# Will this change to a Trainium2 kernel pass its check?

The kernel runs 3 model parts in a row (gte, moonl, ernie) on the 8 cores of one Trainium2 chip. It is written with Tile and Bass and kept as a source tree under src/, which a build step joins into one file. The check builds it, runs it in the instruction-level simulator with the race detector on, and compares the outputs with a reference. The source before the change passes.

## The change

~~~diff
--- a/src/common/warm.py
+++ b/src/common/warm.py
@@ -1,5 +1,5 @@
 from src.common.isa import spread
 def keep(k, n, bank):
-    for _ in range(n):
+    for _ in range(n + 1):
         k.nc.tensor.matmul(k.bank.f32(bank, 512).rearrange("p (x n) -> p x n", x=4), k.c.ones[:], spread(k.c.ones[:], 1, 4), start=True, stop=True)
 
~~~

## Review

The change raises the number of matmuls in keep of src/common/warm.py from n to n + 1, each writing a PSUM bank given by the caller. Which lines of src/ call keep or import it, and with which bank and count?

~~~text
$ grep -rnE 'keep\(|warm|\bkeep\b' src
src/gte/turn.py:3:from src.common import warm
src/gte/turn.py:26:        warm.keep(k, WARM[n], 5)
src/gte/mlp.py:1:from src.common import exchange, mlp, norms, warm
src/gte/mlp.py:22:    warm.keep(k, 6, 1)
src/gte/oproj.py:1:from src.common import exchange, norms, warm
src/gte/oproj.py:13:    warm.keep(k, 6, 5)
src/gte/oproj.py:22:    warm.keep(k, 2, 5)
src/gte/oproj.py:30:    warm.keep(k, 7, 5)
src/moonl/inp.py:1:from src.common import warm
src/moonl/inp.py:21:    warm.keep(k, 5, 7)
src/moonl/oproj.py:1:from src.common import exchange, warm
src/moonl/oproj.py:15:    warm.keep(k, 6, 5)
src/moonl/oproj.py:20:    warm.keep(k, 2, 5)
src/moonl/oproj.py:26:    warm.keep(k, 4, 5)
src/moonl/oproj.py:28:    warm.keep(k, 7, 5)
src/schedule.py:3:from src.common import exchange, warm
src/schedule.py:86:    warm.keep(k, 6, 7)
src/common/warm.py:2:def keep(k, n, bank):
src/common/norms.py:1:from src.common import warm
src/common/norms.py:16:    warm.keep(k, 3, idle)
src/common/norms.py:19:    warm.keep(k, 4, idle)
~~~

The last result listed the callers: banks 5, 7, 1 and the parameter idle in src/common/norms.py, with counts 2 to 7 and WARM[n]. In src/gte/turn.py, which banks are live around the call of keep on line 26, and on what does the engine wait?

~~~text
$ cat -n src/gte/turn.py | sed -n '1,80p'
1	from src.common.isa import ALU, spread
2	from src.common.stream import landed
3	from src.common import warm
4	from src.gte.loads import ORDER
5	WARM = (2, 2, 1, 0, 0)
6	def place(engine_copy, dst, src, tile):
7	    for part in range(2):
8	        col = (128 * tile - 128 + 64 * part) % 640
9	        out = dst[:, :, col : col + 64].rearrange("p t (r j) -> p t r j", r=8)
10	        last = engine_copy(out, src[:, :, 64 * part : 64 * part + 64].rearrange("p t (j r) -> p t r j", r=8))
11	    return last
12	def x_bank(k, n):
13	    return k.bank.all[:, 1024 * (n % 2) : 1024 * (n % 2) + 1024].rearrange("p (b n) -> p b n", b=2)[:, :, 0:384].rearrange("p b (t n) -> p b t n", t=3)
14	def table_bank(k, j):
15	    return k.bank.bf(2 + j, 640)
16	def pe(k, tiles):
17	    pe, g, s = k.nc.tensor, k.g, k.s
18	    pe.wait_ge(s.boot, 17)
19	    for n in tiles:
20	        landed(k, pe, f"x{ORDER[n]}")
21	        if n >= 2:
22	            pe.wait_ge(s.xt_a if n % 2 else s.xt_d, n // 2)
23	        for t in range(6):
24	            last = pe.matmul(x_bank(k, n)[:, t // 3, t % 3, :], g.x[:, ORDER[n], t::6], k.c.id[:], start=True, stop=True)
25	        last.then_inc(s.xp, 1)
26	        warm.keep(k, WARM[n], 5)
27	def pe_biases(k):
28	    pe, s = k.nc.tensor, k.s
29	    pe.wait_ge(s.par_in, 64)
30	    for part in range(2):
31	        last = pe.transpose(k.bank.bf(4, 2, at=2 * part), k.c.b_rows[:, 128 * part : 128 * part + 128], k.c.id[:2, :2])
32	    last.then_inc(s.csp, 1)
33	def pe_tables(k):
34	    pe, g, s = k.nc.tensor, k.g, k.s
35	    pe.wait_ge(s.xt_a, 2)
36	    pe.wait_ge(s.cs4, 3)
37	    for j in range(2):
38	        for tile in range(5):
39	            last = pe.transpose(table_bank(k, j)[:, 128 * tile : 128 * tile + 128], g.cs4[:, tile, j, :], k.c.id[:])
40	        last.then_inc(s.csp, 1)
41	def pe_own(k):
42	    pe, g, s = k.nc.tensor, k.g, k.s
43	    landed(k, pe, "xo")
44	    pe.wait_ge(s.dg, 8)
45	    for t in range(6):
46	        last = pe.transpose(k.bank.bf(1, 480)[:, 80 * t : 80 * t + 80], g.xo[:, t * 128 : t * 128 + 128], k.c.id[:80, :80])
47	    last.then_inc(s.own, 1)
48	def evacuate(k, engine_copy, engine, n, sem):
49	    engine.wait_ge(k.s.xp, n + 1)
50	    for b in range(2):
51	        last = place(engine_copy, k.g.xT[:, 3 * b : 3 * b + 3], x_bank(k, n)[:, b], ORDER[n])
52	    last.then_inc(sem, 1)
53	def table(k, engine_copy, engine, j, dst):
54	    engine.wait_ge(k.s.csp, j + 2)
55	    for tile in range(5):
56	        last = place(engine_copy, dst[:].unsqueeze(1), table_bank(k, j)[:, 128 * tile : 128 * tile + 128].unsqueeze(1), tile)
57	    last.then_inc(k.s.tab, 1)
58	def dve(k):
59	    nc, c, s = k.nc, k.c, k.s
60	    nc.vector.wait_ge(s.boot, 16)
61	    nc.vector.tensor_copy(c.id[:], c.id_f[:]).then_inc(s.boot, 1)
62	    for j in range(2):
63	        for q in range(4):
64	            nc.vector.memset(c.pick[32 * q : 32 * q + 32, j : j + 1], float(q % 2 == j))
65	    for n in (0, 2):
66	        evacuate(k, nc.vector.tensor_copy, nc.vector, n, s.xt_d)
67	    nc.vector.wait_ge(s.csp, 1)
68	    nc.vector.tensor_copy(c.qkb[:], k.bank.bf(4, 4)).then_inc(s.par, 1)
69	    evacuate(k, nc.vector.tensor_copy, nc.vector, 4, s.xt_d)
70	    table(k, nc.vector.tensor_copy, nc.vector, 0, k.g.cosT)
71	def act(k):
72	    nc, s = k.nc, k.s
73	    for n in (1, 3):
74	        evacuate(k, nc.scalar.copy, nc.scalar, n, s.xt_a)
75	    table(k, nc.scalar.copy, nc.scalar, 1, k.g.sinT)
76	def act_own(k):
77	    k.nc.scalar.wait_ge(k.s.own, 1)
78	    k.nc.scalar.copy(k.g.xoT[:].rearrange("p t n -> p (t n)"), k.bank.bf(1, 480)).then_inc(k.s.own, 1)
79	def pool(k):
80	    nc, g, s = k.nc, k.g, k.s
~~~

The definition of the bank object was not in the printed lines. Which files outside gte and moonl define it, that is, where do f32, bf and all of the PSUM banks get their memory?

~~~text
$ grep -rnE 'def (f32|bf|all|__getattr__)|Bank|psum|PSUM|ones' src
src/gte/mlp.py:36:    mlp.sum_dve(k, g.x1[:].rearrange("p t n -> p (t n)"), g.psum, g.u[:], (s.xp1_1, s.xp1_2, s.xp1_3), 0)
src/gte/mlp.py:44:        exchange.to_die(k, [(x, g.psum[:, x - 1], g.part[:, x - 1], arrived)], s.s_part)
src/gte/attn.py:27:        return nc.tensor.matmul(st, k.c.ones[:], diag[:, 320 * h : 320 * h + 320], start=False, stop=True)
src/gte/attn.py:41:    k.nc.tensor.wait_ge(k.s.ones, 2)
src/gte/plan.py:21:    ("psum", (P, 3, 480), BF), ("u", (P, 480), F32), ("mT", (P, 6, 80), BF),
src/gte/qkv.py:39:            pe.matmul(v_bank(k, i)[:, j], k.c.ones[0:1, :], g.bv[:], start=True, stop=False)
src/gte/qkv.py:51:    act.wait_ge(s.ones, 2)
src/gte/qkv.py:90:    k.nc.gpsimd.memset(g.v[:, :, :, 64:65], 1.0).then_inc(k.s.ones, 1)
src/ernie/mlp.py:41:    k.nc.gpsimd.memset(k.e.x2A[:, 1:8, :], 0.0).then_inc(k.s.ones, 1)
src/ernie/mlp.py:42:    k.nc.gpsimd.memset(k.e.parts[:, 1:8, :], 0.0).then_inc(k.s.ones, 1)
src/ernie/mlp.py:43:    k.nc.gpsimd.wait_ge(k.s.ones, 7)
src/ernie/attn.py:26:        pe.matmul(bank(k, part), k.c.ones[:COLS, :], spread(e.dg[:], 1, n), start=False, stop=True, skip_group_check=True).then_inc(s.emp, 1)
src/ernie/attn.py:27:    pe.matmul(new, k.c.ones[:COLS, :], e.dg[:], start=False, stop=True, skip_group_check=True).then_inc(s.emp, 1)
src/ernie/attn.py:31:        last = pe.matmul(k.bank.f32(0, COLS), k.c.ones[:], e.pT[:, t, :], start=t == 0, stop=t == NK - 1)
src/ernie/qkv.py:17:        last = pe.matmul(k.bank.f32(0, 6).rearrange("p (s n) -> p s n", s=2), k.c.ones[:], e.esq[:, :, t, :], start=t == 0, stop=t == 7)
src/ernie/oproj.py:19:        last = pe.matmul(k.bank.f32(3, 3), k.c.ones[:], e.esq2[:, t, :], start=t == 0, stop=t == 7)
src/moonl/attn.py:21:        return nc.tensor.matmul(st, k.c.ones[:], diag, start=False, stop=True)
src/moonl/attn.py:42:    pe.wait_ge(s.ones, 5)
src/moonl/lift.py:41:    pool.memset(m.mv[:, :, :, 64:65], 1.0).then_inc(s.ones, 1)
src/moonl/lift.py:42:    pool.wait_ge(s.ones, 3)
src/moonl/lift.py:44:        pool.memset(t[96:128], 0.0).then_inc(s.ones, 1)
src/moonl/lift.py:45:    pool.wait_ge(s.ones, 5)
src/schedule.py:85:    k.nc.tensor.wait_ge(k.s.ones, 1)
src/schedule.py:161:    k = SimpleNamespace(tc=tc, nc=nc, ins=ins, outs=outs, s=sems.make(tc), bank=arena.Banks(nc), tables=consts.tables(nc))
src/common/params.py:9:        last = pe.matmul(k.bank.f32(3, 1, at=j), c.ecs_rep[0:1, j].rearrange("p e x -> p (e x)"), c.ones[0:1, 0:1], start=True, stop=True)
src/common/warm.py:4:        k.nc.tensor.matmul(k.bank.f32(bank, 512).rearrange("p (x n) -> p x n", x=4), k.c.ones[:], spread(k.c.ones[:], 1, 4), start=True, stop=True)
src/common/arena.py:21:class Banks:
src/common/arena.py:23:        self.all = nc.alloc_psum_tensor("banks", [P, 8 * BANK], F32)
src/common/arena.py:24:    def f32(self, bank, cols, rows=(0, P), at=0):
src/common/arena.py:26:    def bf(self, bank, cols, rows=(0, P), at=0):
src/common/consts.py:11:    ("id_f", (P, P), F32), ("id", (P, P), BF), ("ones", (P, P), BF), ("mask_f", (P, P), F32), ("mask", (P, P), BF), ("swap_f", (P, P), F32),
src/common/consts.py:30:    nc.scalar.wait_ge(s.ones, 1)
src/common/consts.py:50:    nc.gpsimd.memset(c.ones[:], 1.0).then_inc(s.ones, 1)
src/common/exchange.py:10:    k.nc.gpsimd.wait_ge(k.s.ones, 2)
src/common/sems.py:4:    "boot", "prm", "par_in", "par", "cs4", "wh", "xp", "xt_d", "xt_a", "csp", "tab", "own", "ones", "pcp", "pcd",
src/common/norms.py:4:def colsum(nc, out, ones, src, tiles):
src/common/norms.py:6:        last = nc.tensor.matmul(out, ones, src[:, t, :], start=j == 0, stop=j == len(tiles) - 1)
src/common/norms.py:13:def ln_pe(k, ln, rms, zb, sq, psum, idle):
src/common/norms.py:18:    colsum(nc, psum[0], k.c.ones[:], zb, tiles).then_inc(s.ns, 1)
src/common/norms.py:21:    colsum(nc, psum[1], k.c.ones[:], sq, tiles).then_inc(s.ns, 1)
(48 lines in all)
~~~

The call on line 86 of src/schedule.py uses bank 7 with count 6. What stands in lines 1 to 80 of that file?

~~~text
$ cat -n src/schedule.py | sed -n '1,80p'
1	from types import SimpleNamespace
2	from src.common import arena, attention, consts, params, sems, stream
3	from src.common import exchange, warm
4	from src.common.exchange import FIRST_GOT, SENT
5	from src.ernie import attn as e_attn
6	from src.ernie import keys as e_keys
7	from src.ernie import loads as e_loads
8	from src.ernie import mlp as e_mlp
9	from src.ernie import oproj as e_oproj
10	from src.ernie import plan as e_plan
11	from src.ernie import qkv as e_qkv
12	from src.gte import attn as g_attn
13	from src.gte import loads as g_loads
14	from src.gte import mlp as g_mlp
15	from src.gte import oproj as g_oproj
16	from src.gte import plan as g_plan
17	from src.gte import qkv as g_qkv
18	from src.gte import rows as g_rows
19	from src.gte import turn as g_turn
20	from src.moonl import attn as m_attn
21	from src.moonl import inp as m_inp
22	from src.moonl import lift as m_lift
23	from src.moonl import loads as m_loads
24	from src.moonl import mlp as m_mlp
25	from src.moonl import oproj as m_oproj
26	from src.moonl import plan as m_plan
27	from src.moonl import proj as m_proj
28	from src.moonl import reorder as m_reorder
29	from src.moonl import rows as m_rows
30	def loads(k):
31	    s, gate = k.s, stream.gate
32	    values = e_loads.values(k)
33	    items = g_loads.own(k) + g_loads.up_w(k) + g_loads.down_w(k) + m_loads.queries(k)
34	    items += [gate(s.s_mix, 2 * SENT)] + m_loads.latent(k)
35	    items += [gate(s.s_x1, 3 * SENT)] + m_loads.out_w(k) + m_loads.gate_up_w(k)
36	    items += [gate(s.s_part, 3 * SENT), gate(s.dn, 4)] + e_loads.keys(k)
37	    items += [gate(s.s_lat, 4 * SENT)] + m_loads.down_w(k) + e_loads.small(k) + e_loads.gate_w(k)
38	    items += [gate(s.s_mmix, SENT)] + values
39	    items += [gate(s.s_h2, 3 * SENT)] + e_loads.queries(k)
40	    items += [gate(s.kev_a, 8), gate(s.kev_d, 9)] + e_loads.out_w(k)
41	    items += [gate(s.s_mpart, 3 * SENT), gate(s.s_y, SENT)] + e_loads.up_w(k)
42	    return items
43	def sp(k):
44	    nc, s = k.nc, k.s
45	    first = g_loads.inputs(k) + g_loads.out_w(k) + g_loads.gate_w(k)
46	    stream.issue(k, first, window=sems.RING)
47	    k.pid = nc.sync.partition_id()
48	    rest = loads(k)
49	    k.at = stream.places(first + rest)
50	    stream.issue(k, rest, len(first))
51	    for arrived, n, done in ((s.l0, 2, s.done0), (s.l1, 4, s.done1)):
52	        nc.sync.wait_ge(s.rw, n)
53	        nc.sync.wait_ge(arrived, FIRST_GOT)
54	        nc.sync.nop().then_inc(done, 1)
55	def pool(k):
56	    nc, s = k.nc, k.s
57	    consts.pool(k)
58	    g_qkv.pool_fill(k)
59	    g_qkv.pool(k, k.g.wkh, k.g.wk, "wk")
60	    g_turn.pool(k)
61	    g_qkv.pool(k, k.g.wqh, k.g.wq, "wq")
62	    exchange.hello(k)
63	    consts.pool_loads(k)
64	    attention.pool(k, k.ga)
65	    g_attn.pool(k)
66	    g_oproj.pool(k)
67	    m_reorder.pool(k)
68	    g_mlp.pool(k)
69	    m_inp.pool(k)
70	    m_proj.pool(k)
71	    m_lift.pool(k)
72	    g_rows.pool(k)
73	    attention.pool(k, k.ma)
74	    e_mlp.clear(k)
75	    m_attn.pool(k)
76	    m_oproj.pool(k)
77	    m_mlp.pool(k)
78	    m_rows.pool(k)
79	    e_oproj.pool(k)
80	    e_mlp.pool(k)
~~~

Line 5 of turn.py gives WARM 0 for n = 3 and 4, so keep issued nothing there before; the change issues one write to bank 5. The printed lines of schedule.py did not show line 86. In what order does the tensor engine run the stages from line 81 on, and which follow the tiles 3 and 4?

~~~text
$ cat -n src/schedule.py | sed -n '81,160p'
81	    for sem, sends in ((s.s_mpart, 3), (s.s_y, 1), (s.sent, 7)):
82	        nc.gpsimd.wait_ge(sem, sends * SENT)
83	def pe(k):
84	    k.pid_pe = k.nc.tensor.partition_id()
85	    k.nc.tensor.wait_ge(k.s.ones, 1)
86	    warm.keep(k, 6, 7)
87	    g_turn.pe(k, (0, 1, 2))
88	    g_turn.pe_biases(k)
89	    g_qkv.pe(k, 0)
90	    g_turn.pe(k, (3, 4))
91	    g_turn.pe_tables(k)
92	    g_qkv.pe(k, 1)
93	    g_qkv.pe(k, 2)
94	    g_qkv.pe_values(k)
95	    g_attn.pe(k, k.ga)
96	    g_turn.pe_own(k)
97	    params.pe(k)
98	    g_oproj.pe(k)
99	    g_mlp.pe(k)
100	    m_inp.pe(k)
101	    m_proj.pe(k)
102	    g_rows.pe(k)
103	    e_keys.pe(k)
104	    m_lift.pe(k)
105	    m_attn.pe(k, k.ma)
106	    m_oproj.pe(k)
107	    m_mlp.pe(k)
108	    m_rows.pe(k)
109	    e_qkv.pe(k)
110	    e_attn.pe(k)
111	    e_oproj.pe(k)
112	    e_mlp.pe(k)
113	    e_mlp.finish_pe(k)
114	def act(k):
115	    consts.act_loads(k)
116	    k.nc.scalar.preload_act_table_set("natural_log_exp_and_others")
117	    g_turn.act(k)
118	    g_qkv.act(k)
119	    attention.act(k, k.ga)
120	    g_turn.act_own(k)
121	    g_oproj.act(k)
122	    g_mlp.act(k)
123	    m_inp.act(k)
124	    m_proj.act(k)
125	    e_keys.act(k)
126	    m_lift.act(k)
127	    attention.act(k, k.ma)
128	    m_oproj.act(k)
129	    m_mlp.act(k)
130	    m_rows.act(k)
131	    e_qkv.act(k)
132	    e_attn.act(k)
133	    e_oproj.act(k)
134	    e_mlp.act(k)
135	    e_mlp.finish_act(k)
136	def dve(k):
137	    k.pid_dve = k.nc.vector.partition_id()
138	    g_turn.dve(k)
139	    g_qkv.dve(k)
140	    attention.dve(k, k.ga)
141	    params.dve(k)
142	    g_oproj.dve(k)
143	    g_mlp.dve(k)
144	    m_inp.dve(k)
145	    m_proj.dve(k)
146	    g_rows.dve(k)
147	    e_keys.dve(k)
148	    m_lift.dve(k)
149	    attention.dve(k, k.ma)
150	    m_oproj.dve(k)
151	    m_mlp.dve(k)
152	    m_rows.dve(k)
153	    e_qkv.dve(k)
154	    m_rows.dve_land(k)
155	    e_attn.dve(k)
156	    e_oproj.dve(k)
157	    e_mlp.dve(k)
158	    e_mlp.finish_dve(k)
159	def run(tc, ins, outs):
160	    nc = tc.nc
~~~

The hazard at tiles 3 and 4 depends on what holds bank 5 then. What does src/gte/qkv.py place in its BANKS and VBANKS, and what does each engine wait for before it reads or rewrites them?

~~~text
$ cat -n src/gte/qkv.py | sed -n '1,60p'
1	from concourse import bass
2	from src.common.isa import ACT, ALU, spread
3	from src.common.stream import landed
4	BANKS = ((4, 5), (6, 7), (0, 1))
5	VBANKS = ((2, (0, 1)), (3, (2, 3)), (4, (4,)))
6	def block_bank(k, b, part):
7	    return k.bank.f32(BANKS[b][part], 320)
8	def v_bank(k, i):
9	    bank, tiles = VBANKS[i]
10	    return k.bank.f32(bank, 192 * len(tiles)).rearrange("p (t n) -> p t n", n=192)
11	def pe(k, b):
12	    pe, g, s = k.nc.tensor, k.g, k.s
13	    mine = k.pid_pe % 2
14	    if b == 0:
15	        pe.wait_ge(s.xt_d, 2)
16	        pe.wait_ge(s.xt_a, 1)
17	        pe.wait_ge(s.wh, 4)
18	        pe.wait_ge(s.par, 1)
19	    elif b == 1:
20	        pe.wait_ge(s.xt_a, 2)
21	        pe.wait_ge(s.xt_d, 3)
22	    else:
23	        pe.wait_ge(s.wh, 8)
24	    cols = bass.ds(mine * 320, 320) if b == 2 else slice(320 * b, 320 * b + 320)
25	    w = g.wqh if b == 2 else g.wkh
26	    for part in range(2):
27	        for t in range(6):
28	            last = pe.matmul(block_bank(k, b, part), w[:, t, part, :], g.xT[:, t, cols], start=t == 0, stop=t == 5)
29	        last.then_inc(s.qk, 1)
30	def pe_values(k):
31	    pe, g, s = k.nc.tensor, k.g, k.s
32	    landed(k, pe, "wv")
33	    landed(k, pe, "bv")
34	    pe.wait_ge(s.tab, 2)
35	    for i, (_, tiles) in enumerate(VBANKS):
36	        if i == 2:
37	            pe.wait_ge(s.raw, 1)
38	        for j, tile in enumerate(tiles):
39	            pe.matmul(v_bank(k, i)[:, j], k.c.ones[0:1, :], g.bv[:], start=True, stop=False)
40	            for t in range(6):
41	                last = pe.matmul(v_bank(k, i)[:, j], g.xT[:, t, tile * 128 : tile * 128 + 128], g.wv[:, t, :], start=False, stop=t == 5)
42	        last.then_inc(s.vp, 1)
43	def act(k):
44	    act, g, s = k.nc.scalar, k.g, k.s
45	    act.wait_ge(s.par, 1)
46	    for b in range(3):
47	        for part in range(2):
48	            act.wait_ge(s.qk, 2 * b + part + 1)
49	            j = 2 * part + (b < 2)
50	            act.activation(g.raw[:, b, part, :], block_bank(k, b, part), ACT.Identity, bias=k.c.qkb[:, j : j + 1]).then_inc(s.raw, 1)
51	    act.wait_ge(s.ones, 2)
52	    for i, (_, tiles) in enumerate(VBANKS):
53	        act.wait_ge(s.vp, i + 1)
54	        act.copy(g.v[:, tiles[0] : tiles[-1] + 1, :, 0:64], v_bank(k, i).rearrange("p t (h d) -> p t h d", h=3)).then_inc(s.vv, 1)
55	def rotate(k, b, out, cols):
56	    dve, g, s = k.nc.vector, k.g, k.s
57	    both = lambda ap: spread(ap, 1, 2)
58	    dve.wait_ge(s.rp, 4 * b)
59	    dve.wait_ge(s.raw, 2 * b + 2)
60	    x = g.raw[:, b]
~~~

Line 23 of src/common/arena.py allocates one PSUM tensor of 8 banks. How do f32 and bf slice it?

~~~text
$ cat -n src/common/arena.py | sed -n '1,35p'
1	from types import SimpleNamespace
2	from src.common.isa import BF, F32, P
3	KB = 1024
4	CONST, CONST_END = 16 * KB, 21 * KB
5	LAND, LAND_END = 21 * KB, 58 * KB
6	ACTS, ACTS_END = 58 * KB, 97 * KB
7	W0, W1, W2, W3, END = 97 * KB, 125 * KB, 137 * KB, 171 * KB, 223 * KB + 512
8	BANK = 512
9	def place(nc, plan):
10	    return SimpleNamespace(**{n: nc.alloc_sbuf_tensor_at(n, list(shape), dtype, offset=off) for n, (off, shape, dtype) in plan.items()})
11	def stack(start, end, *items):
12	    plan, at = {}, start
13	    for name, shape, dtype in items:
14	        size = 4 if dtype == F32 else 2
15	        for n in shape[1:]:
16	            size *= n
17	        plan[name] = (at, shape, dtype)
18	        at += (size + 31) // 32 * 32
19	    assert at <= end, (items[0][0], at, end)
20	    return plan
21	class Banks:
22	    def __init__(self, nc):
23	        self.all = nc.alloc_psum_tensor("banks", [P, 8 * BANK], F32)
24	    def f32(self, bank, cols, rows=(0, P), at=0):
25	        return self.all[rows[0]:rows[1], bank * BANK + at : bank * BANK + at + cols]
26	    def bf(self, bank, cols, rows=(0, P), at=0):
27	        return self.all[rows[0]:rows[1], bank * BANK + at // 2 : bank * BANK + (at + cols) // 2].bitcast(BF)
~~~

qkv.py line 4 puts block 0, part 1 in bank 5; schedule.py lines 89 and 90 run tiles 3 and 4 right after it, and act reads the result of block 0, part 1 in qkv.act, after table waits for csp 3. Which lines of src/ increment or wait on csp, and could another increment let act through early?

~~~text
$ grep -rnE '\bcsp\b' src
src/gte/turn.py:32:    last.then_inc(s.csp, 1)
src/gte/turn.py:40:        last.then_inc(s.csp, 1)
src/gte/turn.py:54:    engine.wait_ge(k.s.csp, j + 2)
src/gte/turn.py:67:    nc.vector.wait_ge(s.csp, 1)
src/common/sems.py:4:    "boot", "prm", "par_in", "par", "cs4", "wh", "xp", "xt_d", "xt_a", "csp", "tab", "own", "ones", "pcp", "pcd",
~~~

If the keys of block 0, part 1 become sums of ones, the scores change by a large factor. Does the softmax in src/common/attention.py subtract a maximum taken from the same scores, so that no infinity arises?

~~~text
$ cat -n src/common/attention.py | sed -n '1,80p'
1	from src.common.isa import ACT, ALU, AX, cast
2	def pe(k, a):
3	    pe, s = k.nc.tensor, k.s
4	    def score(n):
5	        if n >= a.slots:
6	            pe.wait_ge(s.rd, a.m0 + n - a.slots + 1)
7	        a.scores(n).then_inc(s.sm, 1)
8	    def mix(n):
9	        h, i = divmod(n, a.t)
10	        if i == 0 and h >= 2:
11	            pe.wait_ge(s.nm, a.h0 + h - 1)
12	        last = a.values(h, i)
13	        if i == a.t - 1:
14	            last.then_inc(s.pv, 1)
15	    for n in a.tiles[0]:
16	        score(n)
17	    last = len(a.tiles) * a.t - 1
18	    for n in range(last + 1):
19	        h, i = divmod(n, a.t)
20	        ahead = a.tiles[h + 1] if h + 1 < len(a.tiles) else ()
21	        if n >= 2:
22	            pe.wait_ge(s.p, a.t0 + n - 1)
23	        if i == 0:
24	            pe.wait_ge(s.dg, a.m0 + a.tiles[h][-1] + 1)
25	        a.scores_t(h, i).then_inc(s.st, 1)
26	        if n >= 2:
27	            mix(n - 2)
28	        if i < len(ahead):
29	            score(ahead[i])
30	    for n in (last - 1, last):
31	        pe.wait_ge(s.p, a.t0 + n + 1)
32	        mix(n)
33	def pool(k, a):
34	    pool, s = k.nc.gpsimd, k.s
35	    for n in range(a.tiles[-1][-1] + 1):
36	        rows = a.bank_m(n).shape[0]
37	        if rows < 128:
38	            pool.wait_ge(s.dg, a.m0 + n)
39	        pool.wait_ge(s.rd, a.m0 + n + 1)
40	        pool.tensor_scalar(a.diag[:rows, n, :rows], k.c.id[:rows, :rows], a.mx[:rows, n : n + 1], -1.0, op0=ALU.mult, op1=ALU.mult).then_inc(s.dg, 1)
41	def act(k, a):
42	    act, s = k.nc.scalar, k.s
43	    for h in range(len(a.tiles)):
44	        if h >= 2:
45	            act.wait_ge(s.pv, a.h0 + h - 1)
46	        for i in range(a.t):
47	            act.wait_ge(s.st, a.t0 + a.t * h + i + 1)
48	            for out, cols in a.weights(h, i):
49	                last = act.activation(out, a.bank_t(h, i)[:, cols], ACT.Exp, scale=a.scale)
50	            last.then_inc(s.p, 1)
51	def dve(k, a):
52	    dve, s = k.nc.vector, k.s
53	    def maxima(n):
54	        ps = a.bank_m(n)
55	        rows = ps.shape[0]
56	        dve.wait_ge(s.sm, a.m0 + n + 1)
57	        dve.tensor_reduce(a.mx[:rows, n : n + 1], ps, axis=AX.X, op=ALU.max).then_inc(s.rd, 1)
58	    def normal(h):
59	        out, mixed, sums, recip = a.normal(h)
60	        dve.wait_ge(s.pv, a.h0 + h + 1)
61	        dve.reciprocal(recip, sums).then_inc(s.ls, 1)
62	        dve.wait_ge(s.ls, a.h0 + h + 1)
63	        dve.tensor_tensor(out, mixed, cast(recip, mixed.shape[-1]), op=ALU.mult).then_inc(s.nm, 1)
64	    for h, tiles in enumerate(a.tiles):
65	        for n in tiles:
66	            maxima(n)
67	        if h >= 2:
68	            normal(h - 2)
69	    for h in range(max(0, len(a.tiles) - 2), len(a.tiles)):
70	        normal(h)
~~~

The raw keys go through rotate in src/gte/qkv.py before attention. What does the file compute from raw, from line 55 on?

~~~text
$ cat -n src/gte/qkv.py | sed -n '55,95p'
55	def rotate(k, b, out, cols):
56	    dve, g, s = k.nc.vector, k.g, k.s
57	    both = lambda ap: spread(ap, 1, 2)
58	    dve.wait_ge(s.rp, 4 * b)
59	    dve.wait_ge(s.raw, 2 * b + 2)
60	    x = g.raw[:, b]
61	    dve.tensor_tensor(g.t[:, 1][0:64], x[64:128], both(g.sinT[64:128, cols]), op=ALU.mult).then_inc(s.rp, 1)
62	    dve.tensor_tensor(g.t[:, 1][64:128], x[0:64], both(g.sinT[0:64, cols]), op=ALU.mult).then_inc(s.rp, 1)
63	    dve.tensor_tensor(g.t[:, 0], x, both(g.cosT[:, cols]), op=ALU.mult).then_inc(s.rp, 1)
64	    dve.wait_ge(s.rp, 4 * b + 3)
65	    dve.tensor_tensor(out, g.t[:, 0], g.t[:, 1], op=ALU.add).then_inc(s.rp, 1)
66	def dve(k):
67	    dve, g, s = k.nc.vector, k.g, k.s
68	    dve.wait_ge(s.tab, 2)
69	    for b in range(2):
70	        cols = slice(320 * b, 320 * b + 320)
71	        rotate(k, b, g.kk[:, :, cols], cols)
72	    rotate(k, 2, g.q[:], bass.ds(k.pid_dve % 2 * 320, 320))
73	    dve.wait_ge(s.rp, 12)
74	    for j, (out, cols) in enumerate(((slice(0, 320), slice(0, 320)), (slice(320, 384), slice(256, 320)), (slice(384, 640), slice(0, 256)))):
75	        dve.tensor_scalar(g.qm[:, out], g.q[:, 0, cols], k.c.pick[:, min(j, 1) : min(j, 1) + 1], None, op0=ALU.mult).then_inc(s.rp, 1)
76	def pool(k, dst, src, name):
77	    pool, s = k.nc.gpsimd, k.s
78	    rows = dst[:].rearrange("p t b (x h d) -> p t b x h d", x=2, h=2)
79	    cols = src[:].rearrange("p t (h x d) -> p t h x d", h=3, x=2)
80	    landed(k, pool, name)
81	    for x in range(2):
82	        pool.tensor_copy(rows[:, :, 0, x], cols[:, :, 0:2, x]).then_inc(s.wh, 1)
83	        pool.tensor_copy(rows[:, :, 1, x, 0], cols[:, :, 2, x]).then_inc(s.wh, 1)
84	def pool_fill(k):
85	    g = k.g
86	    for w in (g.wkh, g.wqh):
87	        k.nc.gpsimd.memset(w[:].rearrange("p t b (x h d) -> p t b x h d", x=2, h=2)[:, :, 1, :, 1], 0.0)
88	    k.nc.gpsimd.memset(g.diag[:, 7, :], 0.0)
89	    k.nc.gpsimd.memset(g.pT[:, :, :, 320:384], 1.0)
90	    k.nc.gpsimd.memset(g.v[:, :, :, 64:65], 1.0).then_inc(k.s.ones, 1)
~~~

The scores are formed in src/gte/attn.py. Which keys and diagonals enter them, on lines 1 to 60?

~~~text
$ cat -n src/gte/attn.py | sed -n '1,60p'
1	from types import SimpleNamespace
2	from src.common import attention, exchange
3	from src.common.exchange import GOT
4	from src.gte.config import SCALE, TILES
5	def weights(g, h, i):
6	    out = g.pT[:, h % 2, i]
7	    return [(out[:, 256:320], slice(0, 64)), (out[:, 0:256], slice(64, 320))] if h == 1 else [(out[:, 0:320], slice(0, 320))]
8	def describe(k):
9	    nc, g = k.nc, k.g
10	    diag = g.diag[:].rearrange("p n q -> p (n q)")
11	    def queries(h):
12	        return g.q[:, 1, :] if h == 2 else g.qm[:, 320 * h : 320 * h + 320]
13	    def keys(h):
14	        return g.kk[:, h // 2]
15	    def bank_m(n):
16	        return k.bank.f32(2 * (n % 2), 640, rows=(0, 64 if n == 7 else 128))
17	    def bank_t(h, i):
18	        return k.bank.f32(4 + (5 * h + i) % 2, 320)
19	    def scores(n):
20	        q = g.qm[:, 128 * n : 128 * n + 128] if n < 5 else g.q[:, 1, 128 * (n - 5) : min(320, 128 * (n - 4))]
21	        for cols in (slice(0, 512), slice(512, 640)):
22	            last = nc.tensor.matmul(bank_m(n)[:, cols], q, keys(n // 5 * 2)[:, cols], start=True, stop=True)
23	        return last
24	    def scores_t(h, i):
25	        st = bank_t(h, i)
26	        nc.tensor.matmul(st, keys(h)[:, 128 * i : 128 * i + 128], queries(h), start=True, stop=False)
27	        return nc.tensor.matmul(st, k.c.ones[:], diag[:, 320 * h : 320 * h + 320], start=False, stop=True)
28	    def bank_v(h):
29	        return k.bank.f32(6 + h % 2, 195).rearrange("p (x d) -> p x d", d=65)
30	    def values(h, i):
31	        for x in range(3):
32	            last = nc.tensor.matmul(bank_v(h)[:, x], g.pT[:, h % 2, i, 128 * x : 128 * x + 128], g.v[:, i, h, :], start=i == 0 and x == 0, stop=i == 4 and x == 2)
33	        return last
34	    def normal(h):
35	        return g.mix[:, :, 64 * h : 64 * h + 64], bank_v(h)[:, :, 0:64], bank_v(h)[:, :, 64], g.rc[:, h % 2, :]
36	    return SimpleNamespace(tiles=TILES, t=5, slots=2, m0=0, t0=0, h0=0, scores=scores, scores_t=scores_t, values=values, bank_m=bank_m, bank_t=bank_t,
37	                           weights=lambda h, i: weights(g, h, i), scale=SCALE, mx=g.mx, diag=g.diag, normal=normal)
38	def pe(k, a):
39	    k.nc.tensor.wait_ge(k.s.rp, 15)
40	    k.nc.tensor.wait_ge(k.s.vv, 3)
41	    k.nc.tensor.wait_ge(k.s.ones, 2)
42	    attention.pe(k, a)
43	def pool(k):
44	    k.nc.gpsimd.wait_ge(k.s.hi, GOT)
45	    k.nc.gpsimd.wait_ge(k.s.nm, 3)
46	    for part, x in ((0, 3), (1, 2)):
47	        exchange.to_all(k, k.g.recv[24 * part : 24 + 16 * part], k.g.mix[64 * part : 64 * part + 64, 0:x], k.s.xa, k.s.s_mix, "rearrange",
48	                        "R (S j) x n -> S (x j) R n", j=8)
~~~

csp rises in turn.py on lines 32 and 40 only, so act passes table at csp 3 after both new matmuls. The maximum is subtracted (attention.py lines 40 and 57, attn.py line 27), and rotate is plain multiply and add. The tolerance of the comparison was not read. Does the check report wrong values?

## Verdict

1. keep now issues n + 1 matmuls. For WARM[n] of 2, 2, 1 and for the other callers, one more write joins at least one to the same bank in the same place. For tiles 3 and 4, WARM is 0 (turn.py line 5), so a write to bank 5, 512 columns wide, appears where none stood.
2. Before, the tensor engine ran qkv.pe(0), then tiles 3 and 4 (schedule.py lines 89 and 90). qkv.py line 4 puts block 0, part 1 in bank 5, columns 0 to 319. Zero matmuls of keep left it intact for act.
3. Now both matmuls overwrite those columns with 128, the sum of 128 ones, since start is True.
4. Race: act runs turn.act first (schedule.py lines 117 and 118). Its table(j = 1) waits for csp 3, which pe_tables raises after both keeps (csp rises in turn.py lines 32 and 40 only). The read on qkv.py line 50 is thus ordered after the writes. Closed.
5. Deadlock: keep has no wait and no increment. Closed.
6. Bad read: arena.py line 23 allocates one tensor for the banks, and it is written. Closed.
7. NaN: the maximum of the same scores is subtracted, in bf16 rounding likely too small to overflow exp. Likely closed.
8. Wrong values weighs most: g.raw[:, 0, 1] becomes 128 plus bias, rotate puts it in g.kk, and scores of head 2 use it for 320 of 640 keys. It fires; the tolerance was not read, but the error is likely far above it.

Forecast: wrong values.

## The check

~~~text
tile_stack_gte_moonl_ernie.py: 43 modules, 1729 lines
Relative error of output 0 in the simulator: 8.687e-01
Relative error of output 1 in the simulator: 9.594e-01
Relative error of output 2 in the simulator: 1.043e+00
E   AssertionError: relative error 8.686559e-01 > 2e-2 in output 0
E   assert 0.8686558539589946 < 0.02
1 failed
~~~

## Finding the cause

Output 0 missed its limit of 2e-2 at 8.687e-01, so wrong values is confirmed. Bank 7 is the candidate for the keep of tiles 3 and 4, since block 1 fills it later. Which lines of src/common name a bank, and do any run before qkv.pe(1)?

~~~text
$ grep -rnE 'bank\.(f32|bf|all)\(?' src/common
src/common/params.py:6:    pe.transpose(k.bank.bf(2, NROWS), c.par_rows[:], c.id[:NROWS, :NROWS]).then_inc(s.pcp, 1)
src/common/params.py:9:        last = pe.matmul(k.bank.f32(3, 1, at=j), c.ecs_rep[0:1, j].rearrange("p e x -> p (e x)"), c.ones[0:1, 0:1], start=True, stop=True)
src/common/params.py:17:    dve.tensor_copy(c.par[:], k.bank.bf(2, NROWS)).then_inc(s.pcd, 1)
src/common/params.py:19:    dve.tensor_copy(c.ecs[:], k.bank.f32(3, 2)).then_inc(s.pcd, 1)
src/common/warm.py:4:        k.nc.tensor.matmul(k.bank.f32(bank, 512).rearrange("p (x n) -> p x n", x=4), k.c.ones[:], spread(k.c.ones[:], 1, 4), start=True, stop=True)
src/common/mlp.py:5:    return k.bank.f32(b, n, rows=(0, cfg.TILES[cfg.GROUPS[g][0]][1]), at=j * n)
src/common/mlp.py:7:    return k.bank.f32(b, len(cfg.GROUPS[g]) * SLOTS * cfg.TOK, rows=(0, cfg.TILES[cfg.GROUPS[g][0]][1]))
src/common/mlp.py:35:    ps = k.bank.f32(4 + slot, cfg.KT * cfg.TOK)
src/common/mlp.py:49:        act.copy(part[:, x - 1], k.bank.f32(4 + x, cfg.KT * cfg.TOK)).then_inc(s.pt, 1)
~~~

The lines in src/common name banks 2 and 3 in params.py; params.pe follows pe_own in schedule.py, after qkv.pe(1). The mlp stages come later too. Does the check pass when the keep in turn.py line 26 writes bank 7, which has no result in it while tiles 0 to 4 are turned?

The assertion names output 0, relative error 8.686559e-01 against 2e-2. WARM in src/gte/turn.py line 5 is 0 for n = 3 and 4, so keep wrote nothing there before; range(n + 1) in src/common/warm.py line 3 now issues one matmul into bank 5 for each. On the tensor engine they come after qkv.pe(0) (src/schedule.py lines 89 and 90), whose part 1 result is in bank 5 (src/gte/qkv.py line 4). The scalar engine reads it on qkv.py line 50, after turn.act, whose table waits for csp 3, an increment later than both writes. It reads 128, the sum of 128 ones, instead of the keys. Bank 7 is free then: qkv.pe(1) fills it after tiles 3 and 4, with start at t == 0.

~~~diff
--- a/src/gte/turn.py
+++ b/src/gte/turn.py
@@ -23,7 +23,7 @@
         for t in range(6):
             last = pe.matmul(x_bank(k, n)[:, t // 3, t % 3, :], g.x[:, ORDER[n], t::6], k.c.id[:], start=True, stop=True)
         last.then_inc(s.xp, 1)
-        warm.keep(k, WARM[n], 5)
+        warm.keep(k, WARM[n], 7)
 def pe_biases(k):
     pe, s = k.nc.tensor, k.s
     pe.wait_ge(s.par_in, 64)
~~~

The check likely passes: the matmuls of keep in turn.py then land in bank 7, before qkv.pe(1) rewrites its columns on the same engine, and the scalar engine reads bank 7 at qk 4. The extra matmul stays at every call.

~~~text
tile_stack_gte_moonl_ernie.py: 43 modules, 1729 lines
Relative error of output 0 in the simulator: 3.685e-03
Relative error of output 1 in the simulator: 6.470e-03
Relative error of output 2 in the simulator: 8.131e-03
1 passed
~~~

## Why

With range(n + 1) in src/common/warm.py, the zero entries of WARM in src/gte/turn.py, n = 3 and 4, each yield one matmul into bank 5. The tensor engine issues both after qkv.pe(0), whose part 1 result lies there, and before pe_tables raises csp to 3. The scalar engine waits for that count in table before qkv.act reads the bank, so by the code it finds 128 instead of the key sums. The changed kernel failed with 8.687e-01 in output 0; with only the bank on line 26 of turn.py set to 7, for all five tiles, it passed with 3.685e-03. No run printed the bank's contents. To carry away: both passing versions put no filler matmul into bank 5 between qkv.pe(0) and the scalar engine's read of its result, and the failing one put two.

Read before the verdict: src/gte/turn.py:1-80, src/schedule.py:1-80, src/schedule.py:81-160, src/gte/qkv.py:1-60, src/common/arena.py:1-35, src/common/attention.py:1-80, src/gte/qkv.py:55-95, src/gte/attn.py:1-60.
